# Will this change to a Trainium2 kernel pass its check?

The kernel runs 3 model parts in a row (sana, mpt1b, qwenmoe) on the 8 cores of one Trainium2 chip. It is written with Tile and Bass and kept as a source tree under src/, which a build step joins into one file. The check builds it, runs it in the instruction-level simulator with the race detector on, and compares the outputs with a reference. The source before the change passes.

## The change

~~~diff
--- a/src/common/matmul.py
+++ b/src/common/matmul.py
@@ -2,5 +2,6 @@
     end = len(lhs) - 1
     for t, l in enumerate(lhs):
         for out, w in outs:
-            kn.nc.tensor.matmul(out, lhsT=l, rhs=w[t], start=first and t == 0, stop=last and t == end)
+            one = kn.nc.tensor.matmul(out, lhsT=l, rhs=w[t], start=first and t == 0, stop=last and t == end)
+    return one
 
--- /dev/null
+++ b/src/common/order.py
@@ -0,0 +1,5 @@
+from concourse import mybir
+WAIT = mybir.DependencyInfo(mybir.DependencyClass.Sync, mybir.DependencyReason.DATA)
+def hold(kn, engine, event, reason):
+    kn.tc.add_manual_dep(engine.nop().ins, event.ins.name, WAIT, reason=reason)
+
--- a/src/common/stream.py
+++ b/src/common/stream.py
@@ -1,12 +1,13 @@
 from src.common.base import BF16, P
+from src.common.order import hold
 RING = 12
-DESCRIPTOR = 2048
+DESCRIPTOR = 1024
 def cut(src):
     run = 2 * src.shape[-1]
     return {"max_dma_last_dim": DESCRIPTOR} if run > DESCRIPTOR and run % DESCRIPTOR == 0 else {}
 class Stream:
     def __init__(self, kn):
-        self.tc, self.nc, self.turn = kn.tc, kn.nc, 0
+        self.kn, self.tc, self.nc, self.turn = kn, kn.tc, kn.nc, 0
         self.ring = [kn.tc.alloc_semaphore(f"stream{i}") for i in range(RING)]
     def load(self, pieces, queue=None):
         queue = queue or self.nc.sync
@@ -20,6 +21,8 @@
                 for sem, (_, loads) in zip(sems, group):
                     for dst, src in loads:
                         queue.dma_start(out=dst, in_=src, **cut(src)).then_inc(sem, 16)
+    def hold(self, event):
+        hold(self.kn, self.nc.sync, event, "loads keep clear of the exchange")
 class Weights:
     def __init__(self, kn, name, cuts, columns):
         self.cuts, self.tiles = list(zip(cuts, cuts[1:])), []
--- a/src/mpt1b/mlp.py
+++ b/src/mpt1b/mlp.py
@@ -8,7 +8,7 @@
     w, h, r = kn["mpt_up"], kn.tile("m_hid", [P, UP], BF16), kn["m_rstd", ("m_x2", s)][:]
     lhs = [kn["g1"][:, s, k, :] for k in range(KT)]
     for i, a in enumerate(halves):
-        accumulate(kn, lhs, [(a[:], [w[k][:, i * HALF : (i + 1) * HALF] for k in range(KT)])])
+        kn.kept["event", "m_up", s] = accumulate(kn, lhs, [(a[:], [w[k][:, i * HALF : (i + 1) * HALF] for k in range(KT)])])
         kn.nc.scalar.activation(out=h[:, i * HALF : (i + 1) * HALF], in_=a[:], func=ACTF.Gelu_apprx_tanh, scale=r)
     return h
 def turn_hidden(kn, s, h):
--- a/src/mpt1b/oproj.py
+++ b/src/mpt1b/oproj.py
@@ -7,7 +7,7 @@
 def project(kn, s):
     acc = kn.psum("acc", [P, COLS], F32)
     w = kn["mpt1b_o"]
-    accumulate(kn, [kn["g0"][:, s, k, :] for k in range(KT)], [(acc[:], [w[k] for k in range(KT)])])
+    kn.kept["event", "m_o", s] = accumulate(kn, [kn["g0"][:, s, k, :] for k in range(KT)], [(acc[:], [w[k] for k in range(KT)])])
     x2 = kn["m_x2"][:, s, :]
     kn.nc.vector.tensor_tensor(out=x2, in0=kn["x3"][:, s, 0:COLS], in1=acc[:], op=ALU.add)
     norm.send_stats(kn, ("m_x2", s), x2)
--- a/src/mpt1b/plan.py
+++ b/src/mpt1b/plan.py
@@ -3,7 +3,7 @@
     "mpt1b_q": ("r3", 0, 1), "mpt1b_k": ("r3", ROWS, 1), "mpt1b_v": ("r3", 2 * ROWS, 1), "mpt1b_o": ("r4", 0, 1),
     "mpt_up": ("r1", 0, 1), "mpt_down": ("r2", 0, 1),
     "m_qk": ("b", 0, 2), "m_v": ("b", 2048, 1), "m_kt": ("b", 3584, 1), "m_qt": ("b", 5120, 3), "m_p": ("b", 6656, 4), "m_pt": ("b", 9728, 2),
-    "m_hid": ("b", 0, 2), "m_hid_t": ("b", 4096, 2), "m_part": ("a", 0, 2),
+    "m_hid": ("b", 0, 2), "m_hid_t": ("b", 4096, 2), "m_part": ("r4", 0, 2),
     "m_x2": ("c", 0, 1), "y1": ("c", 4480, 3), "m_rows": ("c", 6720, 2), "m_cols": ("c", 7744, 5),
     "slope": ("con", 1952, 1), "slope_row": ("con", 1984, 1), "place": ("con", 2496, 1),
     "m_max": ("con", 3264, 4), "m_sum": ("con", 3392, 4), "m_rstd": ("con", 3520, 6), "gains": ("d", 1152, 1),
--- a/src/mpt1b/qkv.py
+++ b/src/mpt1b/qkv.py
@@ -9,7 +9,7 @@
     accs = [kn.psum("acc", [P, COLS], F32) for _ in range(3)]
     r = kn["m_rstd", ("x3", s)][:]
     weights = [[kn[f"mpt1b_{n}"][k] for k in range(KT)] for n in "qkv"]
-    accumulate(kn, [kn["g1"][:, s, k, :] for k in range(KT)], [(a[:], w) for a, w in zip(accs, weights)])
+    kn.kept["event", "m_qkv", s] = accumulate(kn, [kn["g1"][:, s, k, :] for k in range(KT)], [(a[:], w) for a, w in zip(accs, weights)])
     qk = kn.tile("m_qk", [P, 2 * COLS], BF16)
     kn.nc.vector.tensor_scalar(out=qk[:, 0:COLS], in0=accs[0][:], scalar1=r, scalar2=SCALE, op0=ALU.mult, op1=ALU.mult)
     kn.evac.scale(qk[:, COLS:], accs[1][:], r, "act")
--- a/src/qwenmoe/plan.py
+++ b/src/qwenmoe/plan.py
@@ -1,6 +1,6 @@
 ROWS = 16 * 256 * 2
 PLACES = {
-    "qwenmoe_q": ("r3", 0, 1), "qwenmoe_k": ("r3", ROWS, 1), "qwenmoe_v": ("r3", 2 * ROWS, 1), "q_wo": ("r4", 0, 1),
+    "qwenmoe_q": ("r3", 0, 1), "qwenmoe_k": ("r3", ROWS, 1), "qwenmoe_v": ("r3", 2 * ROWS, 1), "q_wo": ("r1", 0, 1),
     "key_t": ("kt", 0, 1), "k_raw": ("a", 0, 4), "values": ("x", 0, 1), "q_ht": ("st", 2112, 1),
     "q_bias": ("b", 8192, 1), "q_cos": ("d", 0, 1), "q_sin": ("d", 256, 1), "q_p": ("con", 1984, 1), "sum_tmp": ("con", 768, 1), "eye16": ("con", 768, 1),
 }
--- a/src/sana/plan.py
+++ b/src/sana/plan.py
@@ -7,6 +7,6 @@
     "sana_qt": ("b", 5120, 2), "state": ("b", 6656, 1), "key_sum": ("b", 7424, 1), "den": ("b", 7456, 2), "scaled": ("b", 7520, 1),
     "xn": ("c", 0, 2), "res": ("c", 0, 1), "x3": ("c", 4480, 1),
     "rows0": ("c", 6720, 1), "rows1": ("c", 7488, 1), "rows2": ("c", 8256, 1), "rows3": ("c", 9024, 1), "rows4": ("c", 9792, 1),
-    "sana_g_m": ("d", 0, 1), "sana_b_m": ("d", 576, 1), "x_own": ("r3", 0, 1), "b_o": ("r3", 2240, 1),
+    "sana_g_m": ("d", 0, 1), "sana_b_m": ("d", 576, 1), "x_own": ("kt", 0, 1), "b_o": ("kt", 2240, 1),
 }
 
--- a/src/schedule.py
+++ b/src/schedule.py
@@ -28,7 +28,6 @@
     load(loads.up(kn))
     for prepare in (state.prepare, down.prepare, keys.prepare, attend.prepare, kn.const.attention):
         prepare(kn)
-    load(keys.load(kn, i) for i in range(4))
     load(loads.down(kn))
     load(norms.gain_loads(kn) + attend.slope_loads(kn))
     load(mpt_loads.qkv(kn))
@@ -48,28 +47,18 @@
     mix.send_mix(kn, 2, mixes[2])
     mixes[3] = mix.mix(kn, 3, qkv.turn_queries(kn, qs[3]))
     mix.send_mix(kn, 3, mixes[3])
-    keys.turn(kn, 0, "act")
-    keys.turn(kn, 1, "dve")
-    keys.turn(kn, 2, "act")
-    keys.turn(kn, 3, "dve")
-    kn.stream.load(keys.load(kn, i) for i in range(4, 8))
-    kn.stream.load(mpt_loads.output(kn))
-    kn.stream.load(mpt_loads.up(kn))
     oproj.project_out(kn, 0)
     oproj.project_out(kn, 1)
     oproj.project_out(kn, 2)
     up.send_normal(kn, 0, up.second_norm(kn, 0))
     oproj.project_out(kn, 3)
     up.send_normal(kn, 1, up.second_norm(kn, 1))
-    keys.turn(kn, 4, "act")
     up.send_normal(kn, 2, up.second_norm(kn, 2))
-    keys.turn(kn, 5, "dve")
     up.send_normal(kn, 3, up.second_norm(kn, 3))
     hs = {0: up.up(kn, 0)}
     for s in range(1, 4):
         hs[s] = up.up(kn, s)
         up.send_hidden(kn, s - 1, hs[s - 1])
-    keys.turn(kn, 6, "act")
     up.send_hidden(kn, 3, hs[3])
     down.down(kn, 0)
     down.down(kn, 1)
@@ -77,17 +66,16 @@
     norms.send_normal(kn, "h1", 0, norms.first(kn, 0))
     down.down(kn, 3)
     norms.send_normal(kn, "h1", 1, norms.first(kn, 1))
-    keys.turn(kn, 7, "act")
     norms.send_normal(kn, "h1", 2, norms.first(kn, 2))
-    for s in range(4):
-        down.send_rows(kn, s)
-        down.store(kn, s)
 def mpt1b(kn):
     mpt_qkv.prepare(kn)
     mpt_oproj.prepare(kn)
     qk, ps = {}, {}
     qk[0] = mpt_qkv.project(kn, 0)
     attend.slope_rows(kn)
+    kn.stream.hold(kn["event", "m_qkv", 0])
+    kn.stream.load(mpt_loads.output(kn))
+    kn.stream.load(mpt_loads.up(kn))
     for s in range(3):
         if s < 2:
             qk[s + 1] = mpt_qkv.project(kn, s + 1)
@@ -96,18 +84,26 @@
         if s:
             attend.send_mix(kn, s - 1, ps[s - 1])
     attend.send_mix(kn, 2, ps[2])
+    for s in range(3):
+        mpt_oproj.project(kn, s)
+    for s in range(3):
+        norms.send_normal(kn, "m_h2", s, norms.second(kn, s))
+    hs = {0: mpt_mlp.up(kn, 0)}
+    kn.stream.hold(kn["event", "m_up", 0])
     kn.stream.load(mpt_loads.down(kn))
-    kn.stream.load(q_loads.values(kn))
+    kn.stream.load(keys.load(kn, i) for i in range(4))
+    hs[1] = mpt_mlp.up(kn, 1)
+    for s in range(4):
+        down.send_rows(kn, s)
+        down.store(kn, s)
+    mpt_mlp.turn_hidden(kn, 0, hs[0])
+    mpt_mlp.down(kn, 0)
+    for i, engine in enumerate(("act", "dve", "act", "dve")):
+        keys.turn(kn, i, engine)
+    kn.stream.load(keys.load(kn, i) for i in range(4, 8))
     kn.stream.load(q_loads.small(kn))
     kn.stream.load(q_loads.qkv(kn))
-    for s in range(3):
-        mpt_oproj.project(kn, s)
-    kn.stream.load(q_loads.output(kn))
-    for s in range(3):
-        norms.send_normal(kn, "m_h2", s, norms.second(kn, s))
-    hs = {0: mpt_mlp.up(kn, 0), 1: mpt_mlp.up(kn, 1)}
-    mpt_mlp.turn_hidden(kn, 0, hs[0])
-    mpt_mlp.down(kn, 0)
+    kn.stream.load(q_loads.values(kn))
     mpt_mlp.turn_hidden(kn, 1, hs[1])
     mpt_mlp.down(kn, 1)
     out.reduce(kn, 0)
@@ -116,10 +112,13 @@
     return hs[2]
 def last(kn, hidden):
     q_qkv.project(kn)
+    kn.stream.load(q_loads.output(kn))
     mpt_mlp.turn_hidden(kn, 2, hidden)
     q_qkv.rotate(kn)
     q_attend.new_score(kn)
     mpt_mlp.down(kn, 2)
+    for i, engine in enumerate(("act", "dve", "act", "dve")):
+        keys.turn(kn, 4 + i, engine)
     q_qkv.masked(kn)
     out.reduce(kn, 1)
     for s in range(2):
~~~

## Review

The diff moves key loads, down.send_rows, keys.turn and stream loads in src/schedule.py and adds holds on the sync queue. Question: what full order of loads, sends and projects surrounds these hunks before the change, and which calls precede the moved key loads?

~~~text
$ cat -n src/schedule.py | sed -n '1,80p'
1	from src.common import vectors
2	from src.mpt1b import attend, norms, out
3	from src.mpt1b import loads as mpt_loads
4	from src.mpt1b import mlp as mpt_mlp
5	from src.mpt1b import oproj as mpt_oproj
6	from src.mpt1b import qkv as mpt_qkv
7	from src.qwenmoe import attend as q_attend
8	from src.qwenmoe import keys
9	from src.qwenmoe import loads as q_loads
10	from src.qwenmoe import norm as q_norm
11	from src.qwenmoe import oproj as q_oproj
12	from src.qwenmoe import qkv as q_qkv
13	from src.sana import down, ln1, loads, mix, oproj, qkv, state, up
14	def head(kn):
15	    load = kn.stream.load
16	    load([ln1.load(kn, 0), ln1.vector_loads(kn), ln1.load(kn, 1), ln1.load(kn, 2), ln1.load(kn, 3)], kn.nc.scalar)
17	    load(loads.heads(kn, "kv", (0, 4, 8, 12, 17)))
18	    load(loads.heads(kn, "q", (0, 8, 17)))
19	    xs = [ln1.normal(kn, s) for s in range(2)]
20	    vectors.turn(kn, "ln1_vec", kn["vec_rows"])
21	    for prepare in (ln1.bias_rows, qkv.prepare):
22	        prepare(kn)
23	    later = []
24	    qkv.keys_values(kn, (0, 1), xs, ("act",), [lambda: later.append(ln1.normal(kn, 2)), lambda: later.append(ln1.normal(kn, 3))])
25	    load(oproj.residual_loads(kn))
26	    load(loads.output(kn))
27	    load(up.vector_loads(kn))
28	    load(loads.up(kn))
29	    for prepare in (state.prepare, down.prepare, keys.prepare, attend.prepare, kn.const.attention):
30	        prepare(kn)
31	    load(keys.load(kn, i) for i in range(4))
32	    load(loads.down(kn))
33	    load(norms.gain_loads(kn) + attend.slope_loads(kn))
34	    load(mpt_loads.qkv(kn))
35	    qkv.keys_values(kn, (2, 3), later, ("act", "dve"))
36	def sana(kn):
37	    qs, mixes = {}, {}
38	    qkv.prepare_rows(kn)
39	    oproj.residual(kn)
40	    qs[0] = qkv.queries(kn, 0)
41	    state.collect(kn)
42	    kn.const.sequences(kn)
43	    for s in range(1, 4):
44	        qs[s] = qkv.queries(kn, s)
45	        if s > 1:
46	            mix.send_mix(kn, s - 2, mixes[s - 2])
47	        mixes[s - 1] = mix.mix(kn, s - 1, qkv.turn_queries(kn, qs[s - 1]))
48	    mix.send_mix(kn, 2, mixes[2])
49	    mixes[3] = mix.mix(kn, 3, qkv.turn_queries(kn, qs[3]))
50	    mix.send_mix(kn, 3, mixes[3])
51	    keys.turn(kn, 0, "act")
52	    keys.turn(kn, 1, "dve")
53	    keys.turn(kn, 2, "act")
54	    keys.turn(kn, 3, "dve")
55	    kn.stream.load(keys.load(kn, i) for i in range(4, 8))
56	    kn.stream.load(mpt_loads.output(kn))
57	    kn.stream.load(mpt_loads.up(kn))
58	    oproj.project_out(kn, 0)
59	    oproj.project_out(kn, 1)
60	    oproj.project_out(kn, 2)
61	    up.send_normal(kn, 0, up.second_norm(kn, 0))
62	    oproj.project_out(kn, 3)
63	    up.send_normal(kn, 1, up.second_norm(kn, 1))
64	    keys.turn(kn, 4, "act")
65	    up.send_normal(kn, 2, up.second_norm(kn, 2))
66	    keys.turn(kn, 5, "dve")
67	    up.send_normal(kn, 3, up.second_norm(kn, 3))
68	    hs = {0: up.up(kn, 0)}
69	    for s in range(1, 4):
70	        hs[s] = up.up(kn, s)
71	        up.send_hidden(kn, s - 1, hs[s - 1])
72	    keys.turn(kn, 6, "act")
73	    up.send_hidden(kn, 3, hs[3])
74	    down.down(kn, 0)
75	    down.down(kn, 1)
76	    down.down(kn, 2)
77	    norms.send_normal(kn, "h1", 0, norms.first(kn, 0))
78	    down.down(kn, 3)
79	    norms.send_normal(kn, "h1", 1, norms.first(kn, 1))
80	    keys.turn(kn, 7, "act")
~~~

Lines 1-80 of src/schedule.py show the order: key loads 0-3 at line 31 in head, keys 4-7 at line 55. The diff's three plan.py hunks move q_wo, m_part, x_own and b_o. Question: which other tiles share r1, r4, kt and a, at which offsets, in src/?

~~~text
$ grep -rnE '\("(r1|r2|r3|r4|kt|a|x|st)", |"(r1|r2|r3|r4|kt|a|x|st)": ' src
src/mpt1b/plan.py:3:    "mpt1b_q": ("r3", 0, 1), "mpt1b_k": ("r3", ROWS, 1), "mpt1b_v": ("r3", 2 * ROWS, 1), "mpt1b_o": ("r4", 0, 1),
src/mpt1b/plan.py:4:    "mpt_up": ("r1", 0, 1), "mpt_down": ("r2", 0, 1),
src/mpt1b/plan.py:6:    "m_hid": ("b", 0, 2), "m_hid_t": ("b", 4096, 2), "m_part": ("a", 0, 2),
src/main.py:24:            kn.kept["x", s] = kn.arena.tile("x", [P, 2240], BF16, part=s, at=4480 * s)
src/main.py:27:        kn.ex = Exchange(kn, stack, SETS, [kn[t][:] for t in ("g0", "g1", "stats", "q_ht", ("x", 0), ("x", 1), ("x", 2), ("x", 3))])
src/qwenmoe/plan.py:3:    "qwenmoe_q": ("r3", 0, 1), "qwenmoe_k": ("r3", ROWS, 1), "qwenmoe_v": ("r3", 2 * ROWS, 1), "q_wo": ("r4", 0, 1),
src/qwenmoe/plan.py:4:    "key_t": ("kt", 0, 1), "k_raw": ("a", 0, 4), "values": ("x", 0, 1), "q_ht": ("st", 2112, 1),
src/sana/plan.py:4:    "sana_wk": ("r1", 0, 1), "sana_wv": ("r1", QKV, 1), "sana_wq": ("r1", 2 * QKV, 1),
src/sana/plan.py:5:    "sana_wo": ("r2", 0, 1), "sana_wup": ("r2", W, 1), "sana_wdown": ("r2", 2 * W, 1),
src/sana/plan.py:10:    "sana_g_m": ("d", 0, 1), "sana_b_m": ("d", 576, 1), "x_own": ("r3", 0, 1), "b_o": ("r3", 2240, 1),
src/common/columns.py:17:        kn.ex.send(key, done[1], cols[0:tail, blocks, :], TAIL, sizes={"a": 2})
src/memory.py:7:    "x": 17920,
src/memory.py:8:    "kt": 16384,
src/memory.py:9:    "st": 2624,
src/memory.py:10:    "r1": 32768,
src/memory.py:11:    "r2": 32768,
src/memory.py:12:    "r3": 24576,
src/memory.py:13:    "r4": 8192,
src/memory.py:15:    "a": 8192,
src/memory.py:21:    "g0": ("g0", 0, 1), "g1": ("g1", 0, 1), "x": ("x", 0, 1), "stats": ("st", 0, 1),
~~~

The table lists m_part beside k_raw in a at offset 0 and q_wo beside mpt1b_o in r4 before the change; src/main.py line 27 gives Exchange the tiles g0, g1, stats, q_ht and x. The diff moves down.send_rows from sana into mpt1b. Question: which lines send, reduce or receive through kn.ex?

~~~text
$ grep -rnE 'kn\.ex\b|ex\.(send|row|put)|"m_part"|"k_raw"|\("x", |"values"|"q_wo"|"x_own"|"b_o"|"key_t"|def hold|add_manual_dep' src
src/mpt1b/mlp.py:22:        kn.ex.settle(2)
src/mpt1b/mlp.py:23:    part = kn.tile("m_part", [P, D], BF16)
src/mpt1b/mlp.py:29:    kn.ex.send(("part", s), got, part[:].rearrange("p (r c) -> p r c", c=COLS), "R p S c -> S p R c", spread="rearrange")
src/mpt1b/mlp.py:30:    kn.ex.arrived(("part", s), [got])
src/mpt1b/plan.py:6:    "m_hid": ("b", 0, 2), "m_hid_t": ("b", 4096, 2), "m_part": ("a", 0, 2),
src/mpt1b/out.py:14:    kn.ex.send(("y1", s), rows(kn, s), kn["y1", s][:], "R p c -> S p (R c)")
src/mpt1b/out.py:15:    kn.ex.arrived(("y1", s), [rows(kn, s)])
src/main.py:24:            kn.kept["x", s] = kn.arena.tile("x", [P, 2240], BF16, part=s, at=4480 * s)
src/main.py:27:        kn.ex = Exchange(kn, stack, SETS, [kn[t][:] for t in ("g0", "g1", "stats", "q_ht", ("x", 0), ("x", 1), ("x", 2), ("x", 3))])
src/qwenmoe/plan.py:3:    "qwenmoe_q": ("r3", 0, 1), "qwenmoe_k": ("r3", ROWS, 1), "qwenmoe_v": ("r3", 2 * ROWS, 1), "q_wo": ("r4", 0, 1),
src/qwenmoe/plan.py:4:    "key_t": ("kt", 0, 1), "k_raw": ("a", 0, 4), "values": ("x", 0, 1), "q_ht": ("st", 2112, 1),
src/qwenmoe/loads.py:11:    return Weights(kn, "q_wo", (0, 1, 2), D).pieces(lambda a, b, t: [(t[:], src[:, a:b, :])])
src/qwenmoe/loads.py:13:    t = kn.keep("values", [P, PAIRS, 2, E], BF16)
src/qwenmoe/attend.py:40:    acc, cache = kn.psum("aux", [P, HEADS, SEQS], F32), kn["values"]
src/qwenmoe/oproj.py:8:    part, w, mix = scratch.view(kn, "part"), kn["q_wo"], scratch.view(kn, "mix")
src/qwenmoe/oproj.py:14:    kn.ex.send(("y2", 0), got, part, "R p c -> S (R p) c")
src/qwenmoe/oproj.py:15:    kn.ex.arrived(("y2", 0), [got])
src/qwenmoe/keys.py:7:    kn.keep("key_t", [P, P, QUARTER], BF16)
src/qwenmoe/keys.py:9:    raw = kn.keep("k_raw", [P, STEP, E], BF16, slot=i)
src/qwenmoe/keys.py:13:    raw, ps = kn["k_raw", i], kn.psum("tp", [P, STEP, P], BF16)
src/qwenmoe/keys.py:16:    kn.evac.copy(kn["key_t"][:, :, i * STEP : (i + 1) * STEP], ps[:].rearrange("e j p -> e p j"), engine)
src/qwenmoe/keys.py:18:    return kn["key_t"][:, 4 * pair : 4 * pair + 4, :].rearrange("e q j -> e (q j)")
src/sana/down.py:16:    kn.ex.send(("y0", s), x[:, 0:2048], x3[:, 0:256], "R p c -> S p (R c)")
src/sana/down.py:17:    kn.ex.send(("y0", s), x[:, 2048:], x3[:, 256:COLS], "R p c -> S p (R c)")
src/sana/down.py:18:    kn.ex.arrived(("y0", s), [x[:]])
src/sana/plan.py:10:    "sana_g_m": ("d", 0, 1), "sana_b_m": ("d", 576, 1), "x_own": ("r3", 0, 1), "b_o": ("r3", 2240, 1),
src/sana/oproj.py:7:    x, b = kn.keep("x_own", [P, 4, COLS], BF16), kn.keep("b_o", [P, COLS], BF16)
src/sana/oproj.py:15:    kn.nc.gpsimd.tensor_tensor(out=res[:], in0=kn["x_own"][:], in1=kn["b_o"][:].unsqueeze(1).to_broadcast([P, 4, COLS]), op=ALU.add)
src/schedule.py:141:        kn.ex.settle()
src/common/norm.py:7:    kn.ex.send(key, dst, st[rows, :], "R p c -> S p R c")
src/common/norm.py:8:    kn.ex.arrived(key, [dst])
src/common/columns.py:11:        kn.ex.send(key, done[0], cols[:, 0:blocks, :], SPREAD, sizes={"q": spread})
src/common/columns.py:14:        kn.ex.send(key, done[0], cols[:, 0:blocks, :], MAIN)
src/common/columns.py:17:        kn.ex.send(key, done[1], cols[0:tail, blocks, :], TAIL, sizes={"a": 2})
src/common/columns.py:18:    kn.ex.arrived(key, done)
src/memory.py:21:    "g0": ("g0", 0, 1), "g1": ("g1", 0, 1), "x": ("x", 0, 1), "stats": ("st", 0, 1),
~~~

The list shows parts sent at src/mpt1b/mlp.py lines 22-30, y0 into x at src/sana/down.py lines 16-18, and key_t kept at src/qwenmoe/keys.py line 7 while x_own moves into kt. Question: in src/memory.py, when does a kept tile end?

~~~text
$ cat -n src/memory.py | sed -n '1,80p'
1	from src.mpt1b.plan import PLACES as MPT1B
2	from src.qwenmoe.plan import PLACES as QWENMOE
3	from src.sana.plan import PLACES as SANA
4	REGIONS = {
5	    "g0": 20480,
6	    "g1": 20480,
7	    "x": 17920,
8	    "kt": 16384,
9	    "st": 2624,
10	    "r1": 32768,
11	    "r2": 32768,
12	    "r3": 24576,
13	    "r4": 8192,
14	    "con": 3712,
15	    "a": 8192,
16	    "b": 11264,
17	    "c": 10560,
18	    "d": 2688,
19	}
20	COMMON = {
21	    "g0": ("g0", 0, 1), "g1": ("g1", 0, 1), "x": ("x", 0, 1), "stats": ("st", 0, 1),
22	    "ident": ("con", 0, 1), "block": ("con", 256, 1), "causal": ("con", 512, 1),
23	    "vec_rows": ("con", 768, 1), "ln1_vec": ("con", 1024, 1), "ln_stats": ("con", 1184, 2),
24	    "sum16": ("con", 1440, 1), "odd16": ("con", 1472, 1), "ones": ("con", 1504, 1), "half": ("con", 1536, 1),
25	    "stat_out": ("con", 1568, 6), "mean_var": ("con", 1760, 4), "rstd": ("con", 1888, 2),
26	}
27	PLACES = COMMON | SANA | MPT1B | QWENMOE
28	BANKS = {"acc": (0, 4), "tp": (4, 2), "aux": (6, 2)}
~~~

The list named the ex.send, ex.arrived and ex.settle calls in the mlp.py, down.py, out.py and schedule.py lines, without showing how kn.ex counts. Question: how does Exchange assign sets and semaphores, and what does settle wait for when the send_rows calls come after the m_h2 sends?

~~~text
$ cat -n src/common/exchange.py | sed -n '1,75p'
1	from collections import deque
2	from src.common.base import GROUPS
3	DEPTH = 4
4	class Exchange:
5	    def __init__(self, kn, stack, sets, shared):
6	        self.cc = stack.enter_context(kn.tc.collective(replica_groups=GROUPS, sems=sets + DEPTH, shared_outs=shared))
7	        self.free, self.ring = list(self.cc.sems[DEPTH:]), deque(self.cc.sems[:DEPTH])
8	        self.sets, self.leaving = {}, deque()
9	        self.sent = kn.nc.gpsimd.remote_dma_broadcast_local_sem_inc
10	    def send(self, key, dst, src, pattern, sizes=None, spread="repeat"):
11	        one = self.sets.get(key)
12	        if one is None:
13	            self.settle(DEPTH - 1)
14	            one = self.sets[key] = {"landed": self.free.pop(0), "left": self.ring[0], "due": 0, "sources": []}
15	            self.ring.rotate(-1)
16	            self.leaving.append(one)
17	        one["due"] += self.cc.remote_dma_broadcast_einops(
18	            dst, src, remote_sem=one["landed"], local_sem=one["left"], sizes=sizes, **{spread: pattern}
19	        )
20	        one["sources"].append(src)
21	    def arrived(self, key, buffers):
22	        self.cc.wait_inc(self.sets[key]["landed"], self.sets[key]["due"], acquire=buffers)
23	    def settle(self, leave=0):
24	        while len(self.leaving) > leave:
25	            one = self.leaving.popleft()
26	            n = self.sent * len(one["sources"])
27	            self.cc.wait_inc(one["left"], n, acquire_for_writing=one["sources"], block_collective=True)
~~~

Lines 10-27 of exchange.py show a new key settling down to three leaving sets, and settle waiting on the left semaphore with the sources acquired for writing; memory.py holds regions, places and banks, so the end of kept tiles is open. Question: at the y1 sends seen at src/mpt1b/out.py line 14, what writes y1 at c 4480, where x3 lies?

~~~text
$ cat -n src/mpt1b/out.py | sed -n '1,30p'
1	from src.common.base import ALU, BF16, F32, P
2	from src.common.stream import DESCRIPTOR
3	from src.mpt1b.config import COLS, D
4	from src.mpt1b.mlp import received
5	def reduce(kn, s):
6	    acc, got = kn.psum("aux", [P, COLS], F32), received(kn, s)
7	    for r in range(8):
8	        kn.nc.tensor.matmul(acc[:], lhsT=kn.const.ident[:], rhs=got[:, r, :], start=r == 0, stop=r == 7)
9	    y = kn.keep("y1", [P, COLS], BF16, slot=s)
10	    kn.nc.vector.tensor_tensor(out=y[:], in0=kn["m_x2"][:, s, :], in1=acc[:], op=ALU.add)
11	def rows(kn, s):
12	    return kn["g1"][:, s, 0:16, :].rearrange("p k t -> p (k t)")
13	def send_rows(kn, s):
14	    kn.ex.send(("y1", s), rows(kn, s), kn["y1", s][:], "R p c -> S p (R c)")
15	    kn.ex.arrived(("y1", s), [rows(kn, s)])
16	def store(kn, s):
17	    kn.nc.sync.dma_start(out=kn.outs[1][s * P : (s + 1) * P, :], in_=rows(kn, s), max_dma_last_dim=DESCRIPTOR)
~~~

Out.py lines 9-10 keep y1 in slot s and write it on the vector queue from m_x2; received comes from src/mpt1b/mlp.py. Question: what guard stands at mlp.py line 22's settle(2), and where do the part tiles land while y0 sends are still leaving from x3?

~~~text
$ cat -n src/mpt1b/mlp.py | sed -n '1,40p'
1	from src.common import transpose
2	from src.common.base import ACTF, BF16, F32, P
3	from src.common.matmul import accumulate
4	from src.mpt1b.config import COLS, D, KT, UP
5	HALF = 512
6	def up(kn, s):
7	    halves = [kn.psum("acc", [P, HALF], F32) for _ in range(2)]
8	    w, h, r = kn["mpt_up"], kn.tile("m_hid", [P, UP], BF16), kn["m_rstd", ("m_x2", s)][:]
9	    lhs = [kn["g1"][:, s, k, :] for k in range(KT)]
10	    for i, a in enumerate(halves):
11	        accumulate(kn, lhs, [(a[:], [w[k][:, i * HALF : (i + 1) * HALF] for k in range(KT)])])
12	        kn.nc.scalar.activation(out=h[:, i * HALF : (i + 1) * HALF], in_=a[:], func=ACTF.Gelu_apprx_tanh, scale=r)
13	    return h
14	def turn_hidden(kn, s, h):
15	    ps = transpose.blocks(kn, h, UP // P)
16	    ht = kn.keep("m_hid_t", [P, UP // P, P], BF16, slot=s)
17	    for i, e in enumerate(("dve", "act")):
18	        kn.evac.copy(ht[:, 4 * i : 4 * i + 4, :], ps[:, 4 * i : 4 * i + 4, :], e)
19	def down(kn, s):
20	    w, ht = kn["mpt_down"], kn["m_hid_t", s]
21	    if s == 2:
22	        kn.ex.settle(2)
23	    part = kn.tile("m_part", [P, D], BF16)
24	    for c in range(0, D, HALF):
25	        acc = kn.psum("acc", [P, HALF], F32)
26	        accumulate(kn, [ht[:, k, :] for k in range(UP // P)], [(acc[:], [w[k][:, c : c + HALF] for k in range(UP // P)])])
27	        kn.evac.copy(part[:, c : c + HALF], acc[:], ("dve", "act")[c // HALF % 2])
28	    got = received(kn, s)
29	    kn.ex.send(("part", s), got, part[:].rearrange("p (r c) -> p r c", c=COLS), "R p S c -> S p R c", spread="rearrange")
30	    kn.ex.arrived(("part", s), [got])
31	def received(kn, s):
32	    return kn["g0"][:, s, 0:16, :].rearrange("p (r c) t -> p r (c t)", c=2)
~~~

Lines 20-32 of mlp.py show settle(2) before part 2 alone and got in g0. If four later keys are needed before a y0 set leaves x3, y1 in reduce 0 may come too early or block. Question: which sends and reduces follow out.reduce(kn, 0) in src/schedule.py?

~~~text
$ cat -n src/schedule.py | sed -n '81,150p'
81	    norms.send_normal(kn, "h1", 2, norms.first(kn, 2))
82	    for s in range(4):
83	        down.send_rows(kn, s)
84	        down.store(kn, s)
85	def mpt1b(kn):
86	    mpt_qkv.prepare(kn)
87	    mpt_oproj.prepare(kn)
88	    qk, ps = {}, {}
89	    qk[0] = mpt_qkv.project(kn, 0)
90	    attend.slope_rows(kn)
91	    for s in range(3):
92	        if s < 2:
93	            qk[s + 1] = mpt_qkv.project(kn, s + 1)
94	        mpt_qkv.turn_qk(kn, s, qk[s])
95	        ps[s] = [attend.scores(kn, s, h) for h in range(2)]
96	        if s:
97	            attend.send_mix(kn, s - 1, ps[s - 1])
98	    attend.send_mix(kn, 2, ps[2])
99	    kn.stream.load(mpt_loads.down(kn))
100	    kn.stream.load(q_loads.values(kn))
101	    kn.stream.load(q_loads.small(kn))
102	    kn.stream.load(q_loads.qkv(kn))
103	    for s in range(3):
104	        mpt_oproj.project(kn, s)
105	    kn.stream.load(q_loads.output(kn))
106	    for s in range(3):
107	        norms.send_normal(kn, "m_h2", s, norms.second(kn, s))
108	    hs = {0: mpt_mlp.up(kn, 0), 1: mpt_mlp.up(kn, 1)}
109	    mpt_mlp.turn_hidden(kn, 0, hs[0])
110	    mpt_mlp.down(kn, 0)
111	    mpt_mlp.turn_hidden(kn, 1, hs[1])
112	    mpt_mlp.down(kn, 1)
113	    out.reduce(kn, 0)
114	    q_norm.send_normal(kn)
115	    hs[2] = mpt_mlp.up(kn, 2)
116	    return hs[2]
117	def last(kn, hidden):
118	    q_qkv.project(kn)
119	    mpt_mlp.turn_hidden(kn, 2, hidden)
120	    q_qkv.rotate(kn)
121	    q_attend.new_score(kn)
122	    mpt_mlp.down(kn, 2)
123	    q_qkv.masked(kn)
124	    out.reduce(kn, 1)
125	    for s in range(2):
126	        out.send_rows(kn, s)
127	    scores = q_attend.scores(kn)
128	    q_attend.softmax(kn, scores)
129	    out.reduce(kn, 2)
130	    out.send_rows(kn, 2)
131	    q_attend.values(kn)
132	    q_oproj.project(kn)
133	    for s in range(3):
134	        out.store(kn, s)
135	    q_oproj.finish(kn)
136	def run(kn):
137	    with kn.tc.manual_schedule():
138	        head(kn)
139	        sana(kn)
140	        last(kn, mpt1b(kn))
141	        kn.ex.settle()
~~~

Lines 113-115 show reduce 0 then q_norm.send_normal, which likely carries y1 data to new sends that settle y0_2 and y0_3; if y1_0 must wait for the whole x3, a cycle arises. Question: where do arena.tile, keep and slot placing decide what a new tile over x3 waits for?

~~~text
$ grep -rnE 'arena|def keep|def tile|def psum|def __getitem__|release|tile_pool|overlap|alloc_|kn\["x3"|"x3"|x3 = |def send_rows|def store|dma_start' src
src/mpt1b/qkv.py:10:    r = kn["m_rstd", ("x3", s)][:]
src/mpt1b/out.py:13:def send_rows(kn, s):
src/mpt1b/out.py:16:def store(kn, s):
src/mpt1b/out.py:17:    kn.nc.sync.dma_start(out=kn.outs[1][s * P : (s + 1) * P, :], in_=rows(kn, s), max_dma_last_dim=DESCRIPTOR)
src/mpt1b/norms.py:18:    return center(kn, "x3", s, kn["x3"][:, s, 0:COLS], 0)
src/mpt1b/oproj.py:12:    kn.nc.vector.tensor_tensor(out=x2, in0=kn["x3"][:, s, 0:COLS], in1=acc[:], op=ALU.add)
src/main.py:3:from src.common.arena import Arena
src/main.py:17:def tile_stack_sana_mpt1b_qwenmoe_kernel(tc, ins, outs):
src/main.py:24:            kn.kept["x", s] = kn.arena.tile("x", [P, 2240], BF16, part=s, at=4480 * s)
src/qwenmoe/oproj.py:24:    kn.nc.sync.dma_start(out=kn.outs[2][:, :], in_=y)
src/sana/down.py:6:    kn.keep("x3", [P, 4, COLS], BF16)
src/sana/down.py:10:    x3 = kn["x3"][:, s, :]
src/sana/down.py:13:        norm.send_stats(kn, ("x3", s), x3[:, 0:256])
src/sana/down.py:14:def send_rows(kn, s):
src/sana/down.py:15:    x, x3 = kn["x", s], kn["x3"][:, s, :]
src/sana/down.py:19:def store(kn, s):
src/sana/down.py:20:    kn.nc.sync.dma_start(out=kn.outs[0][SLOTS[s] : SLOTS[s] + P, :], in_=kn["x", s][:])
src/sana/plan.py:8:    "xn": ("c", 0, 2), "res": ("c", 0, 1), "x3": ("c", 4480, 1),
src/common/arena.py:10:        self.sbuf = stack.enter_context(tc.sbuf_pool(name="arena", bufs=1))
src/common/arena.py:11:        self.bank = stack.enter_context(tc.tile_pool(name="banks", bufs=1, space=bass.MemoryType.PSUM))
src/common/arena.py:12:    def tile(self, name, shape, dtype, part=None, at=0):
src/common/arena.py:19:    def psum(self, tag, shape, dtype):
src/common/stream.py:10:        self.ring = [kn.tc.alloc_semaphore(f"stream{i}") for i in range(RING)]
src/common/stream.py:22:                        queue.dma_start(out=dst, in_=src, **cut(src)).then_inc(sem, 16)
src/common/stream.py:27:            self.tiles.append(kn.arena.tile(name, [P, b - a, columns], BF16, part=i, at=a * columns * 2))
src/common/stream.py:29:    def __getitem__(self, k):
src/common/kernel.py:3:    def __init__(self, tc, ins, outs, arena):
src/common/kernel.py:4:        self.tc, self.nc, self.ins, self.outs, self.arena = tc, tc.nc, ins, outs, arena
src/common/kernel.py:5:        self.tile, self.psum = arena.tile, arena.psum
src/common/kernel.py:11:    def keep(self, name, shape, dtype, slot=None):
src/common/kernel.py:16:    def __getitem__(self, name):
src/build.py:3:The modules import each other as usual, by full path: "from src.common.arena import place", "from src.common import arena".
~~~

The grep shows x3 kept whole at src/sana/down.py line 6, the slice of each s taken at line 15, sync stores at line 20, and tiles made in src/common/arena.py lines 10-19 from an sbuf_pool. Question: does arena.tile pin raw addresses, so that tracking is by overlapping bytes, or allocate slots that wait on a whole tile?

~~~text
$ cat -n src/common/arena.py | sed -n '1,40p'
1	import concourse.bass as bass
2	from src.common.base import width
3	BANK = 2048
4	class Arena:
5	    def __init__(self, tc, stack, regions, places, banks):
6	        self.start, at = {}, 0
7	        for name, size in regions.items():
8	            self.start[name], at = (at, size), at + size
9	        self.places, self.banks = places, banks
10	        self.sbuf = stack.enter_context(tc.sbuf_pool(name="arena", bufs=1))
11	        self.bank = stack.enter_context(tc.tile_pool(name="banks", bufs=1, space=bass.MemoryType.PSUM))
12	    def tile(self, name, shape, dtype, part=None, at=0):
13	        region, offset, bufs = self.places[name]
14	        start, size = self.start[region]
15	        slot = -(-width(shape, dtype) // 32) * 32
16	        assert offset + at + bufs * slot <= size, f"{name}: {offset + at} + {bufs} x {slot} bytes in {region} of {size}"
17	        tag = name if part is None else f"{name}_{part}"
18	        return self.sbuf.tile(shape, dtype, name=tag, tag=tag, bufs=bufs, offset=start + offset + at)
19	    def psum(self, tag, shape, dtype):
20	        first, bufs = self.banks[tag]
21	        assert width(shape, dtype) <= BANK, f"{tag}: {shape} is more than a bank"
22	        return self.bank.tile(shape, dtype, name=tag, tag=tag, bufs=bufs, offset=first * BANK)
~~~

Arena.tile lines 12-18 give sbuf_pool an explicit offset for each tag, but the lines do not show whether an overlapping tile waits on bytes or on a whole older tile. Question: what do the docs say of sbuf_pool, overlapping tiles, release and acquire_for_writing?

~~~text
$ grep -rnE 'sbuf_pool|overlapp|acquire_for_writing|last (use|access|reader)|is released|releases? (the|a|its) (tile|slot)|add_manual_dep' docs
(library or docs, not printed)
~~~

The grep pointed to docs/trainium-docs/programming-models/02-tile.md lines 48, 69, 86, 91 and 93: line 48 lets tiles placed by offset overlap and holds a tile's first write back for older tiles on the same bytes. y1_0 needs y0_0 alone by bytes, but perhaps all four y0 settles by tile. Question: is that wait for a whole tile's release, counting later wait_inc users?

~~~text
$ cat -n docs/trainium-docs/programming-models/02-tile.md | sed -n '44,96p'
(library or docs, not printed)
~~~

02-tile.md line 48 answers: a tile's first write waits until overlapping earlier tiles had their last use, so the whole x3 counts, not the bytes of one s. Hazards left open: q_norm, the stream semaphores, arena keep. Question: does the check report the predicted wait cycle between y1_0 and the y0 settles?

## Verdict

1. The change moves down.send_rows 0-3 from the end of sana to after mpt_mlp.up 1, just before mpt_mlp.turn_hidden 0.
2. exchange.py lines 12-16: each new key settles the oldest until three leave, then joins. After y0_3 the leaving sets are y0_0 to y0_3. part 0 settles y0_0 and part 1 settles y0_1. mlp.py lines 21-22 call settle(2) for s == 2 alone, so y0_2 and y0_3 are unsettled at out.reduce(0).
3. out.py lines 9-10 write y1 slot 0 at c 4480, where x3 lies. Tile's rule makes its first write wait for the last use of the whole x3. exchange.py line 27 acquires the y0 sources, slices of x3, so the settle of y0_3 is likely that last use. Before, the h1-era y0 sends were followed by many keys.
4. The next call, q_norm.send_normal, likely sends data made from or after y1_0. Its first key settles y0_2 only, then waits for that data; y0_3 is settled behind it. y1_0 waits for y0_3: a cycle.
5. Other hazards: m_part in r4, q_wo in r1, x_own in kt and values in x reuse bytes under the same Tile rule, with last uses likely earlier; x_own read at schedule line 39 precedes keys.turn. The holds and the 12 stream semaphores were not opened, so they remain open, weighed lower.
Outcome: deadlock.

Forecast: deadlock.

## The check

~~~text
tile_stack_sana_mpt1b_qwenmoe.py: 48 modules, 1192 lines
E   concourse.bass_interp.DeadlockException: Deadlock detected!
E   Tile q_wo_0_2270 (needed by I-2731, InstRemoteWaitInc from src/common/stream.py:20) is waiting for a slot of tag 'q_wo_0' (without tag= or offset=, a tile's tag is its name) of pool 'arena' (bufs=1); live tiles on the bytes of that tag's free slots: mpt_up_0_1397.
E   Tile y1_2156 (needed by I-2157, InstTensorTensor from src/mpt1b/out.py:10) is waiting for a slot of tag 'y1' (without tag= or offset=, a tile's tag is its name) of pool 'arena' (bufs=3); live tiles on the bytes of that tag's free slots: x3_456.
E   If tiles on the same bytes must be live at the same time, give one of them other bytes, for example with offset= or a larger ring window.
Core 0 deadlocked waiting for tile slot q_wo_0_2270 (space=SB, bytes=524288, tag=Some("q_wo_0_arena_95")) in I-2731
Core 0 deadlocked waiting for tile slot y1_2156 (space=SB, bytes=65536, tag=Some("y1_arena_95")) in I-2157
(cores stuck: [0]; every core's waits and its program are in check.log)
1 failed
~~~

## Finding the cause

The build stops: y1 at out.py line 10 waits for a slot held by live x3, so the predicted wait fired; q_wo also waits for live mpt_up, from stream.py line 20. Question: which instructions does check.log list around I-2157 and I-2731?

~~~text
$ grep -rnE 'I-2157|I-2731|x3_456|mpt_up_0_1397|y1_2156|q_wo_0_2270' check.log
2:Core 0, ins I-2159, InstBNStats from src/common/norm.py:4 deadlocked waiting for instruction I-2157, InstTensorTensor from src/mpt1b/out.py:10 to complete in instruction I-2159
5:Core 0, ins I-2164, InstTensorTensor from src/qwenmoe/norm.py:10 deadlocked waiting for instruction I-2157, InstTensorTensor from src/mpt1b/out.py:10 to complete in instruction I-2164
274:Core 0, ins I-2732, InstRemoteWaitInc from src/common/stream.py:20 deadlocked waiting for instruction I-2731, InstRemoteWaitInc from src/common/stream.py:20 to start in instruction I-2732
275:Core 0, ins I-2733, InstNoOp from src/common/stream.py:20 deadlocked waiting for instruction I-2731, InstRemoteWaitInc from src/common/stream.py:20 to start in instruction I-2733
278:Core 0, ins I-2273, BassTileCriticalSection from src/common/stream.py:20 deadlocked waiting for instruction I-2731, InstRemoteWaitInc from src/common/stream.py:20 to start in instruction I-2273
280:Core 0, ins I-2276, InstRemoteWaitInc from src/common/stream.py:20 deadlocked waiting for instruction I-2731, InstRemoteWaitInc from src/common/stream.py:20 to complete in instruction I-2276
712:Core 0, ins I-2398, InstTensorTensor from src/mpt1b/out.py:10 deadlocked waiting for instruction I-2157, InstTensorTensor from src/mpt1b/out.py:10 to start in instruction I-2398
713:Core 0, ins I-2399, InstRemoteDMABroadcastHostgenTriggerAnt from src/common/exchange.py:17 deadlocked waiting for instruction I-2157, InstTensorTensor from src/mpt1b/out.py:10 to complete in instruction I-2399
2711:Core 0, ins I-2579, InstRemoteWaitInc from src/common/exchange.py:27 deadlocked waiting for instruction I-2157, InstTensorTensor from src/mpt1b/out.py:10 to complete in instruction I-2579
2817:Core 0, ins I-2584, BassTilePoolBoundary (release boundary of pool banks) from src/main.py:18 deadlocked waiting for instruction I-2157, InstTensorTensor from src/mpt1b/out.py:10 to complete in instruction I-2584
3108:Core 0, ins I-2585, BassTilePoolBoundary (release boundary of pool arena) from src/main.py:18 deadlocked waiting for instruction I-2157, InstTensorTensor from src/mpt1b/out.py:10 to complete in instruction I-2585
3338:Core 0, ins I-2585, BassTilePoolBoundary (release boundary of pool arena) from src/main.py:18 deadlocked waiting for instruction I-2731, InstRemoteWaitInc from src/common/stream.py:20 to complete in instruction I-2585
3820:Core 0, ins I-2929, BassTileRelease from test_sim_stack_sana_mpt1b_qwenmoe.py::865 deadlocked waiting for instruction I-2157, InstTensorTensor from src/mpt1b/out.py:10 to complete in instruction I-2929
4039:Core 0, ins I-3072, BassTileRelease from test_sim_stack_sana_mpt1b_qwenmoe.py::865 deadlocked waiting for instruction I-2157, InstTensorTensor from src/mpt1b/out.py:10 to complete in instruction I-3072
[cut]
~~~

The lines show norm.py line 4, q_norm line 10 and one exchange.py line 27 wait, I-2579, all behind I-2157; they do not list whole engine queues. Question: which exchange.py line 27 settles stay blocked, and behind which instructions, in check.log?

~~~text
$ grep -rnE 'ins I-(21[5-9]|22[0-9])[0-9], .*(exchange\.py:(17|22|27)|mlp\.py|matmul\.py|columns\.py)' check.log
3:Core 0, ins I-2161, InstRemoteDMABroadcastHostgenTriggerAnt from src/common/exchange.py:17 deadlocked waiting for instruction I-2159, InstBNStats from src/common/norm.py:4 to complete in instruction I-2161
4:Core 0, ins I-2162, InstRemoteWaitInc from src/common/exchange.py:22 deadlocked waiting for instruction I-2161, InstRemoteDMABroadcastHostgenTriggerAnt from src/common/exchange.py:17 to complete in instruction I-2162
13:Core 0, ins I-2170, InstRemoteWaitInc from src/common/exchange.py:27 deadlocked waiting for instruction I-2162, InstRemoteWaitInc from src/common/exchange.py:22 to start in instruction I-2170
14:Core 0, ins I-2171, InstRemoteDMABroadcastHostgenTriggerAnt from src/common/exchange.py:17 deadlocked waiting for instruction I-2169, InstTensorCopy from src/common/evac.py:14 to complete in instruction I-2171
15:Core 0, ins I-2171, InstRemoteDMABroadcastHostgenTriggerAnt from src/common/exchange.py:17 deadlocked waiting for instruction I-2170, InstRemoteWaitInc from src/common/exchange.py:27 to start in instruction I-2171
16:Core 0, ins I-2172, InstRemoteWaitInc from src/common/exchange.py:22 deadlocked waiting for instruction I-2171, InstRemoteDMABroadcastHostgenTriggerAnt from src/common/exchange.py:17 to complete in instruction I-2172
17:Core 0, ins I-2176, InstMatmult from src/common/matmul.py:5 deadlocked waiting for instruction I-2167, InstMatmult from src/common/transpose.py:10 to start in instruction I-2176
18:Core 0, ins I-2177, InstMatmult from src/common/matmul.py:5 deadlocked waiting for instruction I-2176, InstMatmult from src/common/matmul.py:5 to start in instruction I-2177
19:Core 0, ins I-2178, InstMatmult from src/common/matmul.py:5 deadlocked waiting for instruction I-2177, InstMatmult from src/common/matmul.py:5 to start in instruction I-2178
20:Core 0, ins I-2179, InstMatmult from src/common/matmul.py:5 deadlocked waiting for instruction I-2178, InstMatmult from src/common/matmul.py:5 to start in instruction I-2179
21:Core 0, ins I-2180, InstMatmult from src/common/matmul.py:5 deadlocked waiting for instruction I-2179, InstMatmult from src/common/matmul.py:5 to start in instruction I-2180
22:Core 0, ins I-2181, InstMatmult from src/common/matmul.py:5 deadlocked waiting for instruction I-2180, InstMatmult from src/common/matmul.py:5 to start in instruction I-2181
23:Core 0, ins I-2182, InstMatmult from src/common/matmul.py:5 deadlocked waiting for instruction I-2181, InstMatmult from src/common/matmul.py:5 to start in instruction I-2182
24:Core 0, ins I-2183, InstMatmult from src/common/matmul.py:5 deadlocked waiting for instruction I-2182, InstMatmult from src/common/matmul.py:5 to start in instruction I-2183
25:Core 0, ins I-2184, InstMatmult from src/common/matmul.py:5 deadlocked waiting for instruction I-2183, InstMatmult from src/common/matmul.py:5 to start in instruction I-2184
[cut]
~~~

The lines show settle I-2170 (exchange.py line 27) stuck behind arrival wait I-2162, send I-2161, norm.py line 4 I-2159 and so y1 I-2157; the up 2 matmuls stall too, likely why mpt_up keeps q_wo out. Question: does settling the y0 sends before reduce 0 open both slots?

The build message names y1 (I-2157, out.py line 10) waiting for live x3. The change moves down.send_rows to just before mpt_mlp.turn_hidden 0. With exchange.py line 13 settling only down to three sets, y0_0 to y0_3 are leaving, part 0 settles y0_0 and part 1 settles y0_1. At out.reduce(0), y0_2 and y0_3 still hold slices of x3, and the y1 slot, which lies on x3's bytes, waits for the last use of the whole x3. Settle I-2170, likely of y0_3, stands behind I-2162, I-2161 and I-2159, which wait for I-2157: a cycle. The matmuls I-2176 onward stand behind transpose I-2167 in the same jam, so up 2 likely cannot finish, mpt_up stays live and q_wo waits in turn.

~~~diff
--- a/src/schedule.py
+++ b/src/schedule.py
@@ -106,6 +106,7 @@
     kn.stream.load(q_loads.values(kn))
     mpt_mlp.turn_hidden(kn, 1, hs[1])
     mpt_mlp.down(kn, 1)
+    kn.ex.settle(2)
     out.reduce(kn, 0)
     q_norm.send_normal(kn)
     hs[2] = mpt_mlp.up(kn, 2)
~~~

The build likely completes: settle(2) leaves part 0 and part 1 and ends the y0_2 and y0_3 use of x3 before y1, so q_norm, up 2 and then q_wo proceed. The run likely passes, though the stream semaphores and holds were not read.

~~~text
tile_stack_sana_mpt1b_qwenmoe.py: 48 modules, 1193 lines
Relative error of output 0 in the simulator: 2.700e-03
Relative error of output 1 in the simulator: 4.006e-03
Relative error of output 2 in the simulator: 4.901e-03
1 passed
~~~

## Why

The change moves the y0 sends, whose sources are slices of x3, to just before mpt_mlp.turn_hidden 0 in src/schedule.py. By exchange.py line 13 each new key settles down to three sets, so part 0 and part 1 settle y0_0 and y0_1 and leave y0_2 and y0_3. The y1 write I-2157 waits for bytes of the live x3. Settle I-2170 stands behind I-2162, I-2161 and I-2159, and these behind I-2157, so Tile's scheduler stopped the build. The log lines do not name the set of I-2170; the count makes it y0_3. One added line, kn.ex.settle(2) before out.reduce(0), made the check pass, and the q_wo wait went too.

In these runs, y1 over x3 failed with two y0 settles issued after out.reduce(0), and held with all four issued before it.

Read before the verdict: src/schedule.py:1-80, src/memory.py:1-80, src/common/exchange.py:1-75, src/mpt1b/out.py:1-30, src/mpt1b/mlp.py:1-40, src/schedule.py:81-150, src/common/arena.py:1-40, docs/trainium-docs/programming-models/02-tile.md:44-96.
